# Will this change to a Trainium2 kernel pass its check?

The kernel runs 3 model parts in a row (ast, owsm, falcon3) on the 8 cores of one Trainium2 chip. It is written with Tile and Bass and kept as a source tree under src/, which a build step joins into one file. The check builds it, runs it in the instruction-level simulator with the race detector on, and compares the outputs with a reference. The source before the change passes.

## The change

~~~diff
--- a/src/ast/config.py
+++ b/src/ast/config.py
@@ -2,9 +2,8 @@
 Q, HALF = 320, 40
 ROOT = 256
 Q_TILES = ((0, 120), (120, 120), (240, 80))
-LOADS = [("a0down1", "a1down2"), ("out1", "merge3")]
+LOADS = [("a0down2", "a1down0"), ("in3", "merge3")]
 EXCHANGES = ["scatter_a0A", "scatter_a0B", "a0h", "a0p", "gather_a1a", "gather_a1b", "scatter_a1A", "scatter_a1B", "a1h", "a1p", "y0"]
 TURN_BANKS, OUT_BANKS, BACK_BANKS, UP_BANKS, BIAS_BANK, WARM_BANK = (4, 5), (0, 1), (4, 5), (2, 3, 6, 7), 7, 6
-AHEAD = 3
 WARM_NORM, WARM_GATHER, WARM_SCATTER, WARM_FEED = 10, (5, 9), 4, 5
 
--- a/src/ast/feed.py
+++ b/src/ast/feed.py
@@ -1,52 +1,16 @@
 from concourse import mybir
 from src.ast import norm
-from src.ast.config import AHEAD, BACK_BANKS, FF, KT, LAYERS, OUT_BANKS, TURN_BANKS, UP_BANKS, WARM_FEED
-from src.common import hidden, warm
-from src.common.arena import T
-from src.common.tokens import Part, Product
+from src.ast.config import BACK_BANKS, FF, KT, LAYERS, OUT_BANKS, TURN_BANKS, UP_BANKS, WARM_FEED
+from src.common import warm
+from src.common.feed import Feed
 ACT = mybir.ActivationFunctionType
-TILES = 6
-HT = FF // 128
 def run(s, l, halves, meanwhile, each):
-    nc, a = s.nc, s.a
-    for i, b in enumerate(UP_BANKS):
-        hidden.open_bank(s, b, f"a{l}b_up", 128 * TILES * (i % 2), TILES, lambda lo: s.rows.pick(f"a{l}b_up", T, lo))
-    warm.keep(s, TURN_BANKS[0], WARM_FEED)
-    ready = norm.feed_forward(s, l, halves)
-    arrived, free = s.exchange.pair(f"a{l}h", a["hpeer"][:, 0:KT, :], a["hmine"][:, 0:KT, :], [ready[-1]])
-    s.free.give("hmine", free)
-    meanwhile()
-    gelu = []
     def up(k, m):
         return s.stream.get(f"a{l}up{k // 2}")[:, k % 2, 128 * m:128 * m + 128]
-    s.free.take(s.act, of=["hidt"])
-    for side, (name, marks) in enumerate((("hmine", ready), ("hpeer", [arrived] * KT))):
-        banks = UP_BANKS[2 * side:2 * side + 2]
-        done = hidden.add_banks(s, banks, TILES, up, [a[name][:, k, :] for k in range(KT)], marks)
-        for b, mark in zip(banks, done):
-            s.act.wait(mark)
-            at = TILES * len(gelu)
-            gelu.append(s.act.step(nc.scalar.activation(a["hidt"][:, at:at + TILES, :].rearrange("p m t -> p (m t)"), a.bank(b, T * TILES), ACT.Gelu_apprx_tanh)))
-            s.free.give(b, gelu[-1])
-    s.stream.done(f"a{l}up2", done[-1])
-    s.free.give("hmine", done[-1])
-    s.table("natural_log_exp")
     def down(k):
         w = s.stream.get(f"a{l}down{k // 4}")
         return lambda m: w[:, k % 4, 128 * m:128 * m + 128]
-    product, part = Product(s, OUT_BANKS, BACK_BANKS, KT, f"a{l}b_down"), Part(s, UP_BANKS[:2], KT)
-    s.pe.wait(gelu[0])
-    for k in range(AHEAD):
-        product.add(down(k), a["hidt"][:, k, :])
-    for k in range(HT):
-        s.pe.wait(gelu[2 + k // TILES])
-        part.add(down(k), a["hidt"][:, HT + k, :], last=k == HT - 1)
-    arrived = part.send(f"a{l}p")
-    for k in range(AHEAD, HT - 2):
-        product.add(down(k), a["hidt"][:, k, :])
-    s.pe.wait(arrived)
-    marks = product.finish([(down(k), a["hidt"][:, k, :]) for k in (HT - 2, HT - 1)] + [part.term()], each, last=l == LAYERS - 1)
-    s.stream.done(f"a{l}down2", product.mark)
-    s.free.give("hidt", product.mark)
-    return marks
+    feed = Feed(s, f"a{l}", KT, FF // 128, (UP_BANKS, OUT_BANKS, BACK_BANKS), up, down, (f"a{l}up2", f"a{l}down2"), f"a{l}b_up", f"a{l}b_down")
+    warm.keep(s, TURN_BANKS[0], WARM_FEED)
+    return feed.run(norm.feed_forward(s, l, halves), ACT.Gelu_apprx_tanh, each, l == LAYERS - 1, meanwhile)
 
--- a/src/ast/first.py
+++ b/src/ast/first.py
@@ -80,7 +80,6 @@
     warm.keep(s, 0, 8, s.a["rows"])
     f.stats(0)
     f.stats(1)
-    biases, row = project.biases(s, 0)
     f.centre(0)
     f.turn(0, 0)
     warm.keep(s, 0, 2, s.a["rows"])
@@ -100,6 +99,7 @@
     f.turn(1, 1)
     f.gains(0, range(4, KT))
     f.keys_and_queries(0, range(2, KT))
+    biases, row = project.biases(s, 0)
     f.centre(4)
     f.turn(2, 0)
     f.gains(1)
--- a/src/ast/project.py
+++ b/src/ast/project.py
@@ -6,10 +6,11 @@
 ALU, ACT = mybir.AluOpType, mybir.ActivationFunctionType
 QA, QB, KA, KB = range(4)
 COLUMNS = {QA: ("q", 0), QB: ("q", 128), KA: ("k", 0), KB: ("k", 128)}
+BANKS0 = (6, 7)
 PART = {"q": 0, "k": 192, "v": 384}
 def biases(s, l):
-    _, columns = fold.bias_columns(s, 1, 0, [(f"a{l}b_{n}", lo, [], []) for n, lo in COLUMNS.values()], [s.qrows.ready()], s.act)
-    return columns, fold.value_row(s, 5, f"a{l}b_v", 192, [], [], s.act)[1]
+    _, columns = fold.bias_columns(s, BANKS0[0], 0, [(f"a{l}b_{n}", lo, [], []) for n, lo in COLUMNS.values()], [s.qrows.ready()], s.act)
+    return columns, fold.value_row(s, BANKS0[1], f"a{l}b_v", 192, [], [], s.act)[1]
 def prepare(s, l):
     w = s.stream.get(f"a{l}qkv", s.pe, s.dve)
     norm_bias = [s.cols[0].col16(f"a{l}b_a", k) for k in range(KT)]
--- /dev/null
+++ b/src/common/feed.py
@@ -0,0 +1,44 @@
+from src.common import hidden
+from src.common.arena import T
+from src.common.tokens import Part, Product
+class Feed:
+    def __init__(self, s, name, kt, ht, banks, up, down, used, bias_up, bias_down):
+        self.s, self.name, self.kt, self.ht, (self.up_banks, self.out_banks, self.back_banks) = s, name, kt, ht, banks
+        self.up, self.down, self.used, self.bias_down = up, down, used, bias_down
+        for i, b in enumerate(self.up_banks):
+            hidden.open_bank(s, b, bias_up, 128 * (ht // 2) * (i % 2), ht // 2, lambda lo: s.rows.pick(bias_up, T, lo))
+    def run(self, ready, function, each, last=False, meanwhile=None):
+        s, a, kt, ht, n = self.s, self.s.a, self.kt, self.ht, self.ht // 2
+        s.free.take(s.pool, of=["psend"])
+        arrived, free = s.exchange.pair(self.name + "h", a["hpeer"][:, 0:kt, :], a["hmine"][:, 0:kt, :], ready)
+        s.free.give("hmine", free)
+        if meanwhile:
+            meanwhile()
+        s.free.take(s.act, of=["hidt"])
+        active = []
+        for side, (source, marks) in enumerate((("hmine", ready), ("hpeer", [arrived] * kt))):
+            banks = self.up_banks[2 * side:2 * side + 2]
+            done = hidden.add_banks(s, banks, n, self.up, [a[source][:, k, :] for k in range(kt)], marks)
+            for b, mark in zip(banks, done):
+                s.act.wait(mark)
+                out = a["hidt"][:, n * len(active):n * len(active) + n, :].rearrange("p m t -> p (m t)")
+                active.append(s.act.step(s.nc.scalar.activation(out, a.bank(b, T * n), function)))
+                s.free.give(b, active[-1])
+        s.stream.done(self.used[0], done[-1])
+        s.free.give("hmine", done[-1])
+        s.table("natural_log_exp")
+        product, part = Product(s, self.out_banks, self.back_banks, kt, self.bias_down), Part(s, self.up_banks[:2], kt)
+        s.pe.wait(active[0])
+        product.add(self.down(0), a["hidt"][:, 0, :])
+        for k in range(ht):
+            s.pe.wait(active[2 + k // n])
+            part.add(self.down(k), a["hidt"][:, ht + k, :], last=k == ht - 1)
+        arrived = part.send(self.name + "p")
+        for k in range(1, ht - 2):
+            product.add(self.down(k), a["hidt"][:, k, :])
+        s.pe.wait(arrived)
+        marks = product.finish([(self.down(k), a["hidt"][:, k, :]) for k in (ht - 2, ht - 1)] + [part.term()], each, last)
+        s.stream.done(self.used[1], product.mark)
+        s.free.give("hidt", product.mark)
+        return marks
+
--- a/src/falcon3/norm.py
+++ b/src/falcon3/norm.py
@@ -7,6 +7,7 @@
 W = XT // PIECES
 def send(s, after):
     nc, a, y, act = s.nc, s.a, s.a["y_bf"][0:T], s.act
+    s.free.take(act, of=["psend"])
     for h in range(2):
         act.wait(after[h])
         mark = act.step(nc.scalar.activation(a["u32"][0:T, 512 * h:512 * h + 512], y[:, 512 * h:512 * h + 512], ACT.Square, accum_out=norm.col(s, SUM + 2 * h)))
--- a/src/main.py
+++ b/src/main.py
@@ -5,6 +5,7 @@
     for n in "qkv":
         spec |= {f"ast_w_{n}": (None, None, QUAD), f"ast_b_{n}": (None, QUAD), f"owsm_w_{n}": (None, ALL), f"owsm_b_{n}": (ALL,)}
     spec |= {"ast_w_up": (None, None, "hbm"), "ast_b_up": (None, "hbm"), "ast_w_down": (None, "hbm", None)}
+    spec |= {"owsm_w_mup": (None, "hbm"), "owsm_b_mup": ("hbm",), "owsm_w_mdown": ("hbm", None)}
     return spec | {"falcon3_w_gate": (None, ALL), "falcon3_w_up": (None, ALL), "falcon3_w_down": (ALL, None)}
 def tile_stack_ast_owsm_falcon3_kernel(tc, ins, outs):
     schedule.run(tc, ins, outs)
--- a/src/owsm/config.py
+++ b/src/owsm/config.py
@@ -1,8 +1,8 @@
-D, KT, XT = 1024, 8, 6
+D, KT, XT, FF = 1024, 8, 6, 1024
 TAPS, MERGE_TAPS = 5, 3
 WIN, EDGE = 82, 3
-LOADS = ("mdown0", "up1")
-EXCHANGES = ["gather_oa", "gather_ob", "edges", "scatter_o"]
+LOADS = ("mdown1", "fdown0")
+EXCHANGES = ["gather_oa", "gather_ob", "edges", "scatter_o", "oh", "op"]
 TURN_BANKS, UNIT_BANKS, GATE_BANKS, UNIT_TURN_BANKS, BIAS_BANK = (4, 5), (2, 3), (0, 1), (6, 7), 7
 CONV_BANKS, LOC_BANKS, ATT_BANKS, MERGE_BANKS = (0, 1), (2, 3), (4, 5), ((6, 7), (0, 1))
 FLIP_BANKS = (2, 3)
--- a/src/owsm/merge.py
+++ b/src/owsm/merge.py
@@ -24,19 +24,18 @@
             s.free.give(b, done)
             copied |= {8 * h + k: done for k in range(k0, k0 + n)}
     s.dve.wait(x_ready)
-    return tail(s, "merge", a["merged"], copied, [8 * h + k for h in ORDER for k in range(8)], lambda b, mark: norm.stat(s, b, a["x"][0:T, 512 * b:512 * b + 512], mark))
-def tail(s, weights, lhs, ready, order, each, last=False):
-    product, terms = Product(s, SUM_BANKS, BACK_BANKS, KT, "b_" + weights), []
+    product, terms = Product(s, SUM_BANKS, BACK_BANKS, KT, "b_merge"), []
+    order = [8 * h + k for h in ORDER for k in range(8)]
     for i, k in enumerate(order):
-        s.pe.wait(ready[k])
-        w, rhs = s.stream.get(f"{weights}{k // 4}"), lhs[:, k, :]
+        s.pe.wait(copied[k])
+        w, rhs = s.stream.get(f"merge{k // 4}"), a["merged"][:, k, :]
         if i < 12:
             mm = product.add(lambda m: w[:, k % 4, 128 * m:128 * m + 128], rhs)
             if k % 4 == 3:
-                s.stream.done(f"{weights}{k // 4}", s.pe.step(mm))
+                s.stream.done(f"merge{k // 4}", s.pe.step(mm))
         else:
             terms.append((lambda m, w=w, k=k: w[:, k % 4, 128 * m:128 * m + 128], rhs))
-    marks = product.finish(terms, each, last)
-    s.stream.done(f"{weights}{order[-1] // 4}", product.mark)
+    marks = product.finish(terms, lambda b, mark: norm.stat(s, b, a["x"][0:T, 512 * b:512 * b + 512], mark))
+    s.stream.done(f"merge{order[-1] // 4}", product.mark)
     return marks
 
--- a/src/owsm/mlp.py
+++ b/src/owsm/mlp.py
@@ -1,8 +1,8 @@
 from concourse import mybir
-from src.common import hidden, norm, warm
+from src.common import norm, warm
 from src.common.arena import T
-from src.owsm import merge
-from src.owsm.config import D, KT, TURN_BANKS, UP_BANKS, WARM_BANK, WARM_MLP
+from src.common.feed import Feed
+from src.owsm.config import BACK_BANKS, D, FF, KT, SUM_BANKS, TURN_BANKS, UP_BANKS, WARM_BANK, WARM_MLP
 ALU, ACT = mybir.AluOpType, mybir.ActivationFunctionType
 def normed(s, halves):
     nc, a, x = s.nc, s.a, s.a["x"][0:T]
@@ -24,20 +24,12 @@
     s.table("silu")
     return marks
 def run(s, halves):
-    nc, a = s.nc, s.a
-    for i, b in enumerate(UP_BANKS):
-        hidden.open_bank(s, b, "b_mup", 512 * i, 4, lambda lo: s.rows.pick("b_mup", T, lo))
+    def up(k, m):
+        return s.stream.get(f"mup{k // 4}")[:, k % 4, 128 * m:128 * m + 128]
+    def down(k):
+        w = s.stream.get(f"mdown{k // 4}")
+        return lambda m: w[:, k % 4, 128 * m:128 * m + 128]
+    feed = Feed(s, "o", KT, FF // 128, (UP_BANKS, SUM_BANKS, BACK_BANKS), up, down, ("mup1", "mdown1"), "b_mup", "b_mdown")
     warm.keep(s, WARM_BANK, WARM_MLP)
-    ready = normed(s, halves)
-    marks = hidden.add_banks(s, UP_BANKS, 4, lambda k, m: s.stream.get(f"mup{k // 2}")[:, k % 2, 128 * m:128 * m + 128], [a["hmine"][:, k, :] for k in range(KT)], ready)
-    s.stream.done("mup3", marks[-1])
-    s.free.take(s.act, of=["hidt"])
-    silu = {}
-    for i, b in enumerate(UP_BANKS):
-        s.act.wait(marks[i])
-        done = s.act.step(nc.scalar.activation(a["hidt"][:, 4 * i:4 * i + 4, :].rearrange("p m t -> p (m t)"), a.bank(b, 320), ACT.Silu))
-        s.free.give(b, done)
-        silu |= {4 * i + m: done for m in range(4)}
-    s.table("natural_log_exp")
-    return [mark for mark, _ in merge.tail(s, "mdown", a["hidt"], silu, range(16), lambda b, mark: None, last=True)]
+    return [mark for mark, _ in feed.run(normed(s, halves), ACT.Silu, lambda b, mark: None, last=True)]
 
--- a/src/owsm/plan.py
+++ b/src/owsm/plan.py
@@ -7,8 +7,8 @@
 def pieces(ins):
     qkv = [((ALL, i), ins["owsm_w_" + n][:, :].rearrange("(k p) n -> p k n", p=128)) for i, n in enumerate("qkv")]
     return ([Piece("oqkv", [128, 3, 8, 128], qkv, late=True)] + matrix(ins, "in", "in", 256, range(4)) + matrix(ins, "out", "out", 512, range(2))
-            + matrix(ins, "oo", "o", 512, range(2)) + matrix(ins, "merge", "merge", 512, (2, 3, 0, 1)) + matrix(ins, "mup", "mup", 256, range(4))
-            + matrix(ins, "mdown", "mdown", 512, range(4)))
+            + matrix(ins, "oo", "o", 512, range(2)) + matrix(ins, "merge", "merge", 512, (2, 3, 0, 1)) + matrix(ins, "mup", "mup", 512, range(2))
+            + matrix(ins, "mdown", "mdown", 512, range(2)))
 def rows(ins):
     out, r = [], 8
     for n in ("in", "mup", "o", "out", "merge", "mdown"):
~~~

## Review

The change moves the feed-forward block into a shared class, splits the OWSM MLP across a pair of cores, adds psend takes and moves the bias sums of layer 0. Which files does src/ hold, and how long is the list?

~~~text
$ wc -l src/*
    1 src/NAME
   34 src/ast/attend.py
    9 src/ast/config.py
   51 src/ast/feed.py
  115 src/ast/first.py
   16 src/ast/layer.py
   39 src/ast/norm.py
   16 src/ast/output.py
   24 src/ast/plan.py
   86 src/ast/project.py
  206 src/build.py
   56 src/common/arena.py
   96 src/common/attention.py
   15 src/common/consts.py
   30 src/common/exchange.py
   36 src/common/fold.py
   18 src/common/hidden.py
   36 src/common/norm.py
   43 src/common/order.py
   12 src/common/section.py
   43 src/common/setup.py
   17 src/common/state.py
   48 src/common/stream.py
   72 src/common/tokens.py
   56 src/common/vectors.py
    8 src/common/warm.py
    7 src/falcon3/config.py
   52 src/falcon3/down.py
   33 src/falcon3/hidden.py
   47 src/falcon3/norm.py
    9 src/falcon3/plan.py
   10 src/main.py
   26 src/owsm/attend.py
   10 src/owsm/config.py
   32 src/owsm/edges.py
   26 src/owsm/layer.py
   29 src/owsm/local.py
   41 src/owsm/merge.py
   42 src/owsm/mlp.py
   49 src/owsm/norm.py
   17 src/owsm/output.py
   27 src/owsm/plan.py
   21 src/owsm/positions.py
   78 src/owsm/project.py
   10 src/owsm/taps.py
   48 src/owsm/unit.py
   84 src/schedule.py
 1881 total
~~~

The list shows 47 entries, 1881 lines in total; src/common/arena.py holds 56 lines. Which byte ranges does that file give to psend, hidt, hmine, hpeer and their neighbours?

~~~text
$ cat -n src/common/arena.py | sed -n '1,56p'
1	from concourse import mybir
2	BF, F32 = mybir.dt.bfloat16, mybir.dt.float32
3	BASE, END = 16512, 229344
4	P, T, C = 128, 80, 8
5	def size(shape, dtype):
6	    n = 1
7	    for d in shape[1:]:
8	        n *= d
9	    return -(-n * (2 if dtype == BF else 4) // 32) * 32
10	def plan(entries, at):
11	    out = {}
12	    for name, shape, dtype in entries:
13	        out[name] = (at, shape, dtype)
14	        at += size(shape, dtype)
15	    return out, at
16	FIXED, AT = plan([
17	    ("ident", [P, P], BF), ("flip", [P, P], BF), ("cols", [P, 384], F32), ("cols16", [P, 32], BF), ("rows", [P, 1024], BF), ("qrows", [P, 640], BF),
18	    ("stats", [P, 64], F32), ("small", [P, 64], F32), ("roots", [P, 16], BF), ("rootb", [P, 2, 320], BF), ("biases", [P, 16], F32), ("x", [P, 1024], F32), ("y_bf", [P, 1024], BF),
19	    ("xhat", [P, 1024], BF), ("xmine", [P, 8 * T], BF), ("hmine", [P, 8, T], BF), ("yt", [P, 8, T], BF), ("hall", [P, C, 6 * T], BF), ("send", [P, 672], BF),
20	    ("hpeer", [P, 8, T], BF), ("precv", [P, 8, T], BF), ("recv", [P, C * 84], BF), ("vrow", [P, 192], BF), ("hidt", [P, 24, T], BF), ("spare", [P, 640], BF),
21	], BASE)
22	ATTEND, ATTEND_END = plan([
23	    ("hallk", [P, 6, C * T], BF), ("qt", [P, 2, 640], BF), ("kt", [P, 2, 640], BF), ("v", [P, 5, 192], BF), ("prob", [P, 3, 640], BF), ("probt", [P, 2, 5, P], BF),
24	], AT)
25	OWSM, OWSM_END = plan([
26	    ("hloc", [P, 8, T], BF), ("aext", [P, 8, 82], BF), ("uext", [P, 8, 86], BF), ("edge", [P, 2, 40], BF), ("edges", [P, 10, 2, 40], BF),
27	    ("valid", [P, 96], BF), ("pick", [P, 2, 96], BF), ("gated", [P, 8, 82], BF), ("pair", [P, 16, 82], BF), ("merged", [P, 16, T], BF),
28	    ("taps", [P, 40, P], BF), ("mtaps", [P, 48, P], BF),
29	], ATTEND_END)
30	OVER = [
31	    plan([("raw", [P, 2, P], F32)], FIXED["hidt"][0]), plan([("u32", [P, 1024], F32)], FIXED["hidt"][0]), plan([("biased", [P, 2, 640], F32)], FIXED["hidt"][0]),
32	    plan([("mixn", [P, 672], BF)], FIXED["send"][0]), plan([("psend", [P, 8, T], BF)], FIXED["spare"][0]), plan([("toeplitz", [P, 2, 1152], BF)], OWSM["pair"][0]), plan([("hankel", [P, 2, 1152], BF)], OWSM["mtaps"][0] + 7680),
33	    plan([("stage", [P, 3, P], BF)], OWSM["gated"][0]), plan([("xall", [P, 5, 768], BF)], OWSM["pair"][0]), plan([("xhats", [P, 5, 768], BF)], ATTEND["v"][0]),
34	    plan([("fall", [P, C, 8 * T], BF), ("fh", [P, 16, 96], BF), ("fsilu", [P, 2, 384], F32), ("fhid", [P, 8, 96], BF)], ATTEND["hallk"][0]),
35	    plan([("fpart", [P, 2048], BF), ("fgot", [P, C, 256], BF), ("fres", [P, 256], BF), ("ffin", [P, 256], BF), ("fout", [P, C, 256], BF)], OWSM["taps"][0]),
36	]
37	RING = OWSM_END
38	PLAN = FIXED | ATTEND | OWSM
39	for over, _ in OVER:
40	    PLAN = PLAN | over
41	assert FIXED["hidt"][0] + size([P, 1280], F32) <= AT and OVER[-2][1] <= ATTEND_END and OVER[-1][1] <= OWSM_END
42	class Arena:
43	    def __init__(self, tc):
44	        self.nc = tc.nc
45	        self.slab = self.nc.alloc_sbuf_tensor("arena", [P, (END - self.nc.sbuf_base) // 2 - 64], BF)
46	        self.psum = self.nc.alloc_psum_tensor("banks", [P, 8, 512], F32)
47	        self.t = {name: self.nc.alloc_sbuf_tensor_at(name, shape, dtype, offset=at) for name, (at, shape, dtype) in PLAN.items()}
48	        self.touched = {}
49	    def __getitem__(self, name):
50	        return self.touch(self.t[name])
51	    def touch(self, tensor):
52	        return self.touched.setdefault(tensor.name, tensor)
53	    def bank(self, b, width, n=1):
54	        return self.psum[:, b:b + n, 0:width] if n > 1 else self.psum[:, b, 0:width]
55	    def bank_bf(self, b, width):
56	        return self.psum[:, b, 0:width // 2].bitcast(BF)
~~~

The list shows src/common/tokens.py with 72 lines. How do Part and Product use psend, the banks and the waits?

~~~text
$ cat -n src/common/tokens.py | sed -n '1,72p'
1	from concourse import mybir
2	from src.common.arena import T
3	ALU = mybir.AluOpType
4	class Part:
5	    def __init__(self, s, banks, tiles):
6	        self.s, self.banks, self.half, self.fresh = s, banks, tiles // 2, True
7	        s.free.take(s.pe, of=banks)
8	    def add(self, weights, rhs, last=False):
9	        for m in range(2 * self.half):
10	            b, j = divmod(m, self.half)
11	            out = self.s.a.bank(self.banks[b], self.half * T)[:, T * j:T * j + T]
12	            self.mm = self.s.nc.tensor.matmul(out, weights(m), rhs, start=self.fresh and j == 0, stop=last, skip_group_check=True)
13	        self.fresh = False
14	    def send(self, name):
15	        s, n, copied = self.s, self.half, []
16	        mark = s.pe.step(self.mm)
17	        s.free.take(s.dve, s.act, of=["psend"])
18	        for b, line in enumerate((s.dve, s.act)):
19	            line.wait(mark)
20	            copy = s.nc.vector.tensor_copy if line is s.dve else s.nc.scalar.copy
21	            copied.append(line.step(copy(s.a["psend"][:, n * b:n * b + n, :].rearrange("p m t -> p (m t)"), s.a.bank(self.banks[b], n * T))))
22	            s.free.give(self.banks[b], copied[b])
23	        got, sent = s.exchange.pair(name, s.a["precv"][:, 0:2 * n, :], s.a["psend"][:, 0:2 * n, :], copied)
24	        s.free.give("psend", sent)
25	        return got
26	    def term(self):
27	        return (lambda m: self.s.a["ident"][:]), (lambda m: self.s.a["precv"][:, m, :])
28	class Product:
29	    def __init__(self, s, banks, back, tiles, bias):
30	        self.s, self.nc, self.banks, self.back, self.half = s, s.nc, banks, back, tiles // 2
31	        s.pe.wait(s.rows.ready())
32	        s.free.take(s.pe, of=banks)
33	        for m in range(tiles):
34	            self.matmul(m, s.rows.row(bias, 128 * m, 128), s.rows.pick(bias, T), start=m % self.half == 0)
35	    def matmul(self, m, lhsT, rhs, start=False, stop=False):
36	        b, j = divmod(m, self.half)
37	        out = self.s.a.bank(self.banks[b], self.half * T)[:, T * j:T * j + T]
38	        return self.nc.tensor.matmul(out, lhsT, rhs, start=start, stop=stop, skip_group_check=True)
39	    def add(self, weights, rhs):
40	        for m in range(2 * self.half):
41	            mm = self.matmul(m, weights(m), rhs)
42	        return mm
43	    def finish(self, terms, each, last=False):
44	        s, nc, a, w = self.s, self.nc, self.s.a, 128 * self.half
45	        out = a["y_bf"] if last else a["x"]
46	        if last:
47	            s.free.take(s.dve, of=["y_bf"])
48	        copied, done = [], []
49	        s.free.take(s.dve, s.act, of=["yt"])
50	        for b, line in enumerate((s.dve, s.act)):
51	            for m in range(self.half * b, self.half * (b + 1)):
52	                for i, (weights, rhs) in enumerate(terms):
53	                    mm = self.matmul(m, weights(m), rhs(m) if callable(rhs) else rhs, stop=i == len(terms) - 1)
54	            self.mark = s.pe.step(mm)
55	            line.wait(self.mark)
56	            copy = nc.vector.tensor_copy if line is s.dve else nc.scalar.copy
57	            copied.append(line.step(copy(a["yt"][:, self.half * b:self.half * (b + 1), :].rearrange("p m t -> p (m t)"), a.bank(self.banks[b], self.half * T))))
58	            s.free.give(self.banks[b], copied[b])
59	        for b in range(2):
60	            s.pe.wait(copied[b])
61	            s.free.take(s.pe, of=[self.back[b]])
62	            ps = a.bank_bf(self.back[b], w)[0:T]
63	            for j in range(self.half):
64	                mm = nc.tensor.transpose(ps[:, 128 * j:128 * j + 128], a["yt"][:, self.half * b + j, :], a["ident"][:])
65	            turned = s.pe.step(mm)
66	            s.dve.wait(turned)
67	            c = slice(w * b, w * b + w)
68	            added = s.dve.step(nc.vector.tensor_tensor(out[0:T, c], a["x"][0:T, c], ps, ALU.add))
69	            s.free.give(self.back[b], added)
70	            done.append((added, each(b, added)))
71	        s.free.give("yt", turned)
72	        return done
~~~

The arena lines place psend over spare after hidt, u32, raw and biased over hidt, and tokens.py shows both sends and takes. Where do free.take and free.give live, and what do they check?

~~~text
$ cat -n src/common/order.py | sed -n '1,43p'
1	class Line:
2	    def __init__(self, tc, eng, name):
3	        self.eng, self.sem, self.n, self.seen = eng, tc.alloc_semaphore(name), 0, {}
4	    def step(self, inst):
5	        inst.then_inc(self.sem, 1)
6	        self.n += 1
7	        return self, self.n
8	    def last(self):
9	        return self, self.n
10	    def unseen(self, *marks):
11	        out = []
12	        for by, n in marks:
13	            if n > self.seen.get(by, 0):
14	                self.seen[by] = n
15	                out.append((by, n))
16	        return out
17	    def wait(self, *marks):
18	        for by, n in self.unseen(*marks):
19	            self.eng.wait_ge(by.sem, n)
20	class Loads:
21	    def __init__(self, tc, name):
22	        self.sem, self.n = tc.alloc_semaphore(name), 0
23	    def start(self, dma):
24	        dma.then_inc(self.sem, 16)
25	        self.n += 16
26	    def all(self):
27	        return self, self.n
28	class Arrival:
29	    def __init__(self, handle):
30	        self.handle, self.sem, self.n = handle, handle.sem, 0
31	    def add(self, n):
32	        self.n += n
33	        return self, self.n
34	class Credits:
35	    def __init__(self):
36	        self.users = {}
37	    def take(self, *lines, of):
38	        for name in of:
39	            marks = self.users.pop(name, ())
40	            for line in lines:
41	                line.wait(*marks)
42	    def give(self, name, *marks):
43	        self.users[name] = [*self.users.get(name, ()), *marks]
~~~

The arena and tokens lines were shown above; src/common/exchange.py holds 30 lines. Which queues, semaphores and counts does pair use, and what does it return?

~~~text
$ cat -n src/common/exchange.py | sed -n '1,30p'
1	from concourse.replica_groups import get_hbm_peer
2	from src.common.order import Arrival
3	CORES = [list(range(8))]
4	class Exchange:
5	    def __init__(self, s, handle, names):
6	        self.s, self.cc = s, handle
7	        self.got = {n: Arrival(handle.sems[2 * i]) for i, n in enumerate(names)}
8	        self.sent = {n: Arrival(handle.sems[2 * i + 1]) for i, n in enumerate(names)}
9	    def _send(self, name, out, in_, after, how):
10	        nc, got, sent = self.s.nc, self.got[name], self.sent[name]
11	        self.s.pool.wait(*after)
12	        inc = self.cc.remote_dma_broadcast_einops(out, in_, remote_sem=got.handle, local_sem=sent.handle, **how)
13	        return got.add(inc), sent.add(nc.gpsimd.remote_dma_broadcast_local_sem_inc)
14	    def gather(self, name, out, in_, pattern, after):
15	        return self._send(name, out, in_, after, {"repeat": pattern})
16	    def scatter(self, name, out, in_, pattern, after):
17	        return self._send(name, out, in_, after, {"rearrange": pattern})
18	    def pair(self, name, out, in_, after):
19	        g, got, sent = self.s.nc.gpsimd, self.got[name], self.sent[name]
20	        marks = self.s.pool.unseen(*after)
21	        for arm in g.switch_core_id(n=128):
22	            peer = get_hbm_peer(arm.pa)
23	            for by, n in marks:
24	                g.wait_ge(by.sem, n)
25	            g.remote_dma(out, in_, got.sem, sent.sem, pid=peer.peer_pid, routing_id=peer.peer_routing_id, dma_engine_mask=peer.peer_dma_mask)
26	        return got.add(16), sent.add(16)
27	    def left(self, name):
28	        return self.sent[name], self.sent[name].n
29	    def settle(self):
30	        self.s.pool.wait(*[(e, e.n) for e in (*self.sent.values(), *self.got.values()) if e.n])
~~~

EXCHANGES is changed in src/owsm/config.py, and src/schedule.py holds 84 lines. How does the schedule order the sections and use that list?

~~~text
$ cat -n src/schedule.py | sed -n '1,80p'
1	from src.ast import config as ast_config
2	from src.ast import layer as ast_layer
3	from src.ast import norm as ast_norm
4	from src.ast import plan as ast_plan
5	from src.common import setup
6	from src.common.arena import BF, T
7	from src.common.exchange import CORES, Exchange
8	from src.common.section import section
9	from src.common.state import State
10	from src.common.stream import Stream
11	from src.falcon3 import config as falcon_config
12	from src.falcon3 import down, hidden
13	from src.falcon3 import norm as falcon_norm
14	from src.falcon3 import plan as falcon_plan
15	from src.owsm import config as owsm_config
16	from src.owsm import edges
17	from src.owsm import layer as owsm_layer
18	from src.owsm import norm as owsm_norm
19	from src.owsm import plan as owsm_plan
20	from src.owsm import positions
21	from src.owsm import taps
22	class Result:
23	    def __init__(self, s, name, width):
24	        self.s, self.name, self.width = s, name, width
25	        self.rows, self.home = s.nc.dram_tensor(name, [640, width], BF, addr_space="Shared"), s.tc.alloc_semaphore(name + "_home")
26	    def send(self, after):
27	        self.got, gone = self.s.exchange.gather(self.name, self.rows[:, :], self.s.a["y_bf"][0:T, 0:self.width], "R t d -> S (R t) d", after)
28	        self.s.free.give("y_bf", gone)
29	    def arrive(self):
30	        self.s.pool.wait(self.got)
31	        self.s.nc.gpsimd.drain().then_inc(self.home, 1)
32	    def done(self):
33	        return self.home, 1, [self.rows[:, :]]
34	    def store(self, out):
35	        s = self.s
36	        s.nc.sync.dma_start(out=out[:, :], in_=self.rows[:, :], max_dma_last_dim=512, cond=s.core(s.sp) == 0)
37	def ast(s):
38	    x, halves = s.a["x"], setup.begin(s)
39	    clean, made, hankel = [], [], []
40	    def own():
41	        s.dve.wait(s.own)
42	        clean.append(edges.clear(s))
43	    def first():
44	        setup.rest(s)
45	        hankel.append(positions.load(s))
46	    def diagonals(l):
47	        for i, c in enumerate(s.cols[1:] if l == 0 else ()):
48	            c.turn(s.ident, ast_config.TURN_BANKS[i])
49	        made.append(taps.build(s, l, ast_config.LAYERS))
50	    def bias():
51	        s.toeplitz = positions.flip(s, hankel[0])
52	    def nothing():
53	        pass
54	    for l in range(ast_config.LAYERS):
55	        others = [bias if l else first, nothing if l else own, lambda: diagonals(l)]
56	        each = owsm_norm.stats(s) if l == ast_config.LAYERS - 1 else ast_norm.stats(s, s.a["x"])
57	        halves = ast_layer.run(s, l, x, halves, others, each)
58	    return halves, made[-1], clean[0]
59	def run(tc, ins, outs):
60	    s = State(tc, ins, outs)
61	    nc, a = s.nc, s.a
62	    y0, y1 = Result(s, "y0", 768), Result(s, "y1", 1024)
63	    names = ast_config.EXCHANGES + owsm_config.EXCHANGES + falcon_config.EXCHANGES
64	    shared = [a[n][:] for n in ("hall", "recv", "edges", "fall", "fgot", "fout")] + [y0.rows[:, :], y1.rows[:, :]]
65	    with nc.allow_low_precision("bf16 matmul operands"), tc.collective(replica_groups=CORES, shared_outs=shared, sems=2 * len(names)) as handle:
66	        s.exchange = Exchange(s, handle, names)
67	        pieces = ast_plan.pieces(ins) + owsm_plan.pieces(ins) + falcon_plan.pieces(ins)
68	        s.stream = Stream(tc, s.sp, s.pe, a.touch, pieces)
69	        with section(s, "layers", [y0.done()]):
70	            halves, made, clean = ast(s)
71	            mark = owsm_layer.branches(s, *owsm_layer.attention(s, halves, clean, y0), made)
72	            got = falcon_norm.send(s, mark)
73	            s.sp.wait(s.exchange.left("gather_fB"))
74	        y0.store(outs[0])
75	        with section(s, "falcon", [y1.done()]):
76	            hid = hidden.run(s, falcon_norm.gain(s, got), lambda mark: y1.send([mark]))
77	            res = down.residual(s, y1.rows, y1.got)
78	            y1.arrive()
79	            got = down.run(s, hid)
80	        y1.store(outs[1])
~~~

Those lines show that a take pops the marks, that pair waits on the pool and returns two counts, and the section order. Open hazards: psend bytes under u32, early pops, bank order. Who uses these tiles?

~~~text
$ grep -rnE 'psend|"u32"|"biased"|"raw"|"spare"|"hidt"|"hpeer"|"precv"|"hmine"' src
src/common/tokens.py:17:        s.free.take(s.dve, s.act, of=["psend"])
src/common/tokens.py:21:            copied.append(line.step(copy(s.a["psend"][:, n * b:n * b + n, :].rearrange("p m t -> p (m t)"), s.a.bank(self.banks[b], n * T))))
src/common/tokens.py:23:        got, sent = s.exchange.pair(name, s.a["precv"][:, 0:2 * n, :], s.a["psend"][:, 0:2 * n, :], copied)
src/common/tokens.py:24:        s.free.give("psend", sent)
src/common/tokens.py:27:        return (lambda m: self.s.a["ident"][:]), (lambda m: self.s.a["precv"][:, m, :])
src/common/arena.py:19:    ("xhat", [P, 1024], BF), ("xmine", [P, 8 * T], BF), ("hmine", [P, 8, T], BF), ("yt", [P, 8, T], BF), ("hall", [P, C, 6 * T], BF), ("send", [P, 672], BF),
src/common/arena.py:20:    ("hpeer", [P, 8, T], BF), ("precv", [P, 8, T], BF), ("recv", [P, C * 84], BF), ("vrow", [P, 192], BF), ("hidt", [P, 24, T], BF), ("spare", [P, 640], BF),
src/common/arena.py:31:    plan([("raw", [P, 2, P], F32)], FIXED["hidt"][0]), plan([("u32", [P, 1024], F32)], FIXED["hidt"][0]), plan([("biased", [P, 2, 640], F32)], FIXED["hidt"][0]),
src/common/arena.py:32:    plan([("mixn", [P, 672], BF)], FIXED["send"][0]), plan([("psend", [P, 8, T], BF)], FIXED["spare"][0]), plan([("toeplitz", [P, 2, 1152], BF)], OWSM["pair"][0]), plan([("hankel", [P, 2, 1152], BF)], OWSM["mtaps"][0] + 7680),
src/common/arena.py:41:assert FIXED["hidt"][0] + size([P, 1280], F32) <= AT and OVER[-2][1] <= ATTEND_END and OVER[-1][1] <= OWSM_END
src/common/setup.py:17:    ones = s.dve.step(nc.vector.memset(a["raw"][:, 0, :], 1.0))
src/common/consts.py:7:    v.wait(g.step(nc.gpsimd.affine_select(out=a["raw"][:, 1, :], in_=a["raw"][:, 0, :], pattern=pattern, compare_op=ALU.is_equal, fill=0.0, base=base, channel_multiplier=1)))
src/common/consts.py:8:    return v.step(nc.vector.tensor_copy(a[out][:], a["raw"][:, 1, :]))
src/common/attention.py:29:            src, sign = s.a["biased"][0:x.nq, t % 2, :].rearrange("q (i r) -> q i r", i=2), -1.0
src/owsm/mlp.py:11:    s.free.take(s.dve, s.act, of=["hmine"])
src/owsm/mlp.py:17:            out, g, b = a["hmine"][:, 4 * i + k, :], s.cols[1].col("g_m", 4 * i + k), s.cols[1].col("b_m", 4 * i + k)
src/owsm/mlp.py:32:    marks = hidden.add_banks(s, UP_BANKS, 4, lambda k, m: s.stream.get(f"mup{k // 2}")[:, k % 2, 128 * m:128 * m + 128], [a["hmine"][:, k, :] for k in range(KT)], ready)
src/owsm/mlp.py:34:    s.free.take(s.act, of=["hidt"])
src/owsm/mlp.py:38:        done = s.act.step(nc.scalar.activation(a["hidt"][:, 4 * i:4 * i + 4, :].rearrange("p m t -> p (m t)"), a.bank(b, 320), ACT.Silu))
src/owsm/mlp.py:42:    return [mark for mark, _ in merge.tail(s, "mdown", a["hidt"], silu, range(16), lambda b, mark: None, last=True)]
src/owsm/unit.py:9:    s.free.take(s.act, of=["psend"])
src/owsm/unit.py:19:        unit.append(s.act.step(nc.scalar.activation(a["u32"][0:T, 512 * i:512 * i + 512], a.bank(b, 512)[0:T], ACT.Gelu_apprx_tanh)))
src/owsm/unit.py:32:    u = s.a["u32"][0:T]
src/ast/norm.py:31:    s.free.take(s.dve, of=["hmine"])
src/ast/norm.py:37:            marks.append(s.dve.step(nc.vector.tensor_scalar(s.a["hmine"][:, 3 * i + k, :], ps[:, k, :], g, b, ALU.mult, ALU.add)))
src/ast/feed.py:16:    arrived, free = s.exchange.pair(f"a{l}h", a["hpeer"][:, 0:KT, :], a["hmine"][:, 0:KT, :], [ready[-1]])
src/ast/feed.py:17:    s.free.give("hmine", free)
src/ast/feed.py:22:    s.free.take(s.act, of=["hidt"])
src/ast/feed.py:23:    for side, (name, marks) in enumerate((("hmine", ready), ("hpeer", [arrived] * KT))):
src/ast/feed.py:29:            gelu.append(s.act.step(nc.scalar.activation(a["hidt"][:, at:at + TILES, :].rearrange("p m t -> p (m t)"), a.bank(b, T * TILES), ACT.Gelu_apprx_tanh)))
src/ast/feed.py:32:    s.free.give("hmine", done[-1])
src/ast/feed.py:40:        product.add(down(k), a["hidt"][:, k, :])
src/ast/feed.py:43:        part.add(down(k), a["hidt"][:, HT + k, :], last=k == HT - 1)
src/ast/feed.py:46:        product.add(down(k), a["hidt"][:, k, :])
src/ast/feed.py:48:    marks = product.finish([(down(k), a["hidt"][:, k, :]) for k in (HT - 2, HT - 1)] + [part.term()], each, last=l == LAYERS - 1)
src/ast/feed.py:50:    s.free.give("hidt", product.mark)
src/falcon3/norm.py:12:        mark = act.step(nc.scalar.activation(a["u32"][0:T, 512 * h:512 * h + 512], y[:, 512 * h:512 * h + 512], ACT.Square, accum_out=norm.col(s, SUM + 2 * h)))
~~~

The diff sets BANKS0 to 6 and 7 in src/ast/project.py. src/ast/first.py has 115 lines. Which banks and waits lie between the old place and the new place of project.biases?

~~~text
$ cat -n src/ast/first.py | sed -n '56,115p'
56	            (b, ps), gain, bias = self.place(g, k), s.cols[0].col("a0g_a", k), s.cols[0].col("a0b_a", k)
57	            line, out = s.dve if k // 3 >= ON_DVE[g] else s.act, s.a["hallk"][:, k, t:t + 128 * len(GROUPS[g])]
58	            line.wait(self.turned[g], s.cols[0].ready)
59	            if line is s.dve:
60	                self.ready[g, k] = line.step(nc.vector.tensor_scalar(out, ps, gain, bias, ALU.mult, ALU.add))
61	            else:
62	                self.ready[g, k] = line.step(nc.scalar.activation(out, ps, ACT.Identity, bias=bias, scale=gain))
63	            s.free.give(b, self.ready[g, k])
64	    def keys_and_queries(self, g, tiles=range(KT), blocks=BLOCKS):
65	        s, a, pe, w = self.s, self.s.a, self.s.pe, self.s.stream.get("a0qkv")
66	        t, n, (c0, c1) = 128 * GROUPS[g][0], 128 * len(GROUPS[g]), CORES[g]
67	        for k in tiles:
68	            pe.wait(self.ready[g, k])
69	            queries = a["hallk"][:, k, :].rearrange("p (c t) -> p c t", c=C)[:, c0:c1, self.half]
70	            for klo, qlo, kb, qb in blocks:
71	                if k == 0 and g != 1:
72	                    s.free.take(pe, of=[kb + g // 2, *([] if g else [qb])])
73	                out = a.bank(kb + t // 512, 512)[:, t % 512:t % 512 + n]
74	                self.nc.tensor.matmul(out, w[:, k, klo:klo + 128], a["hallk"][:, k, t:t + n], start=k == 0 and g != 1, stop=k == KT - 1, skip_group_check=True)
75	                mm = self.nc.tensor.matmul(a.bank(qb, Q)[:, HALF * c0:HALF * c1], w[:, k, qlo:qlo + 128], queries, start=k == 0 and g == 0, stop=k == KT - 1, skip_group_check=True)
76	        return pe.step(mm)
77	def run(s, landed, meanwhile):
78	    f = First(s, landed)
79	    s.pe.wait(s.zeroed)
80	    warm.keep(s, 0, 8, s.a["rows"])
81	    f.stats(0)
82	    f.stats(1)
83	    biases, row = project.biases(s, 0)
84	    f.centre(0)
85	    f.turn(0, 0)
86	    warm.keep(s, 0, 2, s.a["rows"])
87	    s.cols[0].turn(s.ident, 1)
88	    f.stats(2)
89	    f.centre(1)
90	    f.turn(0, 1)
91	    warm.keep(s, 0, 2, s.a["rows"])
92	    f.gains(0, range(2))
93	    f.stats(3)
94	    f.centre(2)
95	    f.turn(1, 0)
96	    f.gains(0, range(2, 4))
97	    f.keys_and_queries(0, range(2))
98	    f.stats(4)
99	    f.centre(3)
100	    f.turn(1, 1)
101	    f.gains(0, range(4, KT))
102	    f.keys_and_queries(0, range(2, KT))
103	    f.centre(4)
104	    f.turn(2, 0)
105	    f.gains(1)
106	    f.keys_and_queries(1)
107	    f.gains(2)
108	    meanwhile()
109	    marks = []
110	    for block in range(2):
111	        done = f.keys_and_queries(2, blocks=BLOCKS[block:block + 1])
112	        kb = BLOCKS[block][2]
113	        keys = s.a.psum[:, kb:kb + 2, :].rearrange("p b f -> p (b f)")[:, 0:640].rearrange("p (i c) -> p i c", i=1)
114	        marks.append(project.evacuate(s, block, keys, (done, done), biases))
115	    return marks, [row]
~~~

The grep showed u32 taking psend in src/owsm/unit.py line 9, so the OWSM pool take may find no marks; psend and bank hazards stay open. Which banks does First place, take and free in its turns, around the new spot of biases?

~~~text
$ cat -n src/ast/first.py | sed -n '1,56p'
1	import concourse.bass as bass
2	from concourse import mybir
3	from src.ast import project
4	from src.ast.config import BIAS_BANK, D, HALF, KT, Q
5	from src.common import norm, warm
6	from src.common.arena import C, P
7	from src.common.order import Loads
8	ALU, ACT = mybir.AluOpType, mybir.ActivationFunctionType
9	GROUPS = ((0, 1), (2, 3), (4,))
10	CORES = ((0, 3), (3, 6), (6, 8))
11	BANKS = ((6, 7), (1, 5), (6, 7))
12	ON_DVE = (2, 1, 1)
13	BLOCKS = ((192, 0, 0, 2), (320, 128, 4, 3))
14	ROOT = 10
15	def load(s):
16	    x, marks = s.ins["ast_x"][:, :].rearrange("(i p) f -> p i f", p=P), []
17	    for lo, hi in ((0, 1), (1, 3), (3, 5)):
18	        loads = Loads(s.tc, f"x{lo}")
19	        loads.start(s.nc.sync.dma_start(out=s.a["xall"][:, lo:hi], in_=x[:, lo:hi]))
20	        marks += [loads.all()] * (hi - lo)
21	    return marks
22	class First:
23	    def __init__(self, s, landed):
24	        self.s, self.nc, self.landed = s, s.nc, landed
25	        self.root, self.centred, self.turned, self.ready = {}, {}, {}, {}
26	        self.half = bass.ds((s.core(s.pe) % 2) * HALF, HALF)
27	    def col(self, at, n=1):
28	        return self.s.a["stats"][:, at:at + n]
29	    def stats(self, i):
30	        s, nc, v, act = self.s, self.nc, self.s.dve, self.s.act
31	        v.wait(self.landed[i])
32	        for h in range(2):
33	            mark = v.step(nc.vector.bn_stats(s.a["small"][:, 12 * i + 6 * h:12 * i + 6 * h + 6], s.a["xall"][:, i, 384 * h:384 * h + 384]))
34	        v.wait(mark)
35	        act.wait(v.step(nc.vector.bn_aggr(self.col(2 * i, 2), s.a["small"][:, 12 * i:12 * i + 12])))
36	        act.wait(act.step(nc.scalar.activation(self.col(ROOT + i), self.col(2 * i + 1), ACT.Ln, bias=self.col(norm.EPS))))
37	        self.root[i] = act.step(nc.scalar.activation(self.col(ROOT + i), self.col(ROOT + i), ACT.Exp, scale=-0.5))
38	    def centre(self, i):
39	        s, v = self.s, self.s.dve
40	        v.wait(self.root[i])
41	        self.centred[i] = v.step(self.nc.vector.tensor_scalar(s.a["xhats"][:, i], s.a["xall"][:, i], self.col(2 * i), self.col(ROOT + i), ALU.subtract, ALU.mult))
42	    def place(self, g, k):
43	        n = 128 * len(GROUPS[g])
44	        return BANKS[g][k // 3], self.s.a.bank_bf(BANKS[g][k // 3], 1024)[:, n * (k % 3):n * (k % 3) + n]
45	    def turn(self, g, j):
46	        s = self.s
47	        s.pe.wait(self.centred[GROUPS[g][j]])
48	        if j == 0:
49	            s.free.take(s.pe, of=BANKS[g])
50	        for k in range(KT):
51	            mm = self.nc.tensor.transpose(self.place(g, k)[1][:, 128 * j:128 * j + 128], s.a["xhats"][:, GROUPS[g][j], 128 * k:128 * k + 128], s.a["ident"][:])
52	        self.turned[g] = s.pe.step(mm)
53	    def gains(self, g, tiles=range(KT)):
54	        s, nc, t = self.s, self.nc, 128 * GROUPS[g][0]
55	        for k in tiles:
56	            (b, ps), gain, bias = self.place(g, k), s.cols[0].col("a0g_a", k), s.cols[0].col("a0b_a", k)
~~~

First takes banks 6 and 7 in turn and gains frees both before the new spot, so biases finds marks for 6 and 7 there. The diff shows biases calling bias_columns and value_row in fold, with banks 6 and 7 after the change. What does src/common/fold.py take, free and wait on in both functions?

~~~text
$ cat -n src/common/fold.py | sed -n '1,36p'
1	from concourse import mybir
2	ALU = mybir.AluOpType
3	def _copy(s, line, out, ps, used):
4	    line = line or s.dve
5	    line.wait(used)
6	    return line.step((s.nc.scalar.copy if line is s.act else s.nc.vector.tensor_copy)(out, ps))
7	def bias_columns(s, bank, at, columns, after, line=None):
8	    nc, pe, n = s.nc, s.pe, len(columns)
9	    pe.wait(*after)
10	    s.free.take(pe, of=[bank])
11	    ps = s.a.bank(bank, n)
12	    for i, (name, lo, tiles, norm_bias) in enumerate(columns):
13	        mm = nc.tensor.matmul(ps[:, i:i + 1], s.qrows.row(name, lo, 128), s.qrows.pick(name, 1), start=True, stop=not tiles)
14	        for k, w in enumerate(tiles):
15	            mm = nc.tensor.matmul(ps[:, i:i + 1], w, norm_bias[k], start=False, stop=k == len(tiles) - 1)
16	    used = pe.step(mm)
17	    done = _copy(s, line, s.a["biases"][:, at:at + n], ps, used)
18	    s.free.give(bank, done)
19	    return used, done
20	def value_row(s, bank, name, n, tiles, norm_bias, line=None):
21	    nc, pe = s.nc, s.pe
22	    s.free.take(pe, of=[bank])
23	    ps = s.a.bank(bank, n)
24	    mm = nc.tensor.matmul(ps, s.qrows.pick(name, 128), s.qrows.row(name, 0, n), start=True, stop=not tiles)
25	    for k, w in enumerate(tiles):
26	        mm = nc.tensor.matmul(ps, norm_bias[k].broadcast_to([128, 128]), w, start=False, stop=k == len(tiles) - 1)
27	    used = pe.step(mm)
28	    done = _copy(s, line, s.a["vrow"][0:1, 0:n], ps[0:1], used)
29	    s.free.give(bank, done)
30	    return used, done
31	def gains(s, out, w, columns, after):
32	    v = s.dve
33	    v.wait(*after)
34	    for k, c in enumerate(columns):
35	        mark = v.step(s.nc.vector.tensor_scalar(out[:, k], w[:, k], c, None, ALU.mult))
36	    return mark
~~~

The fold lines showed bias_columns waiting on qrows in the PE, a wait that now comes later. Does src/common/setup.py, 43 lines, hold anything that leaned on that early wait?

~~~text
$ cat -n src/common/setup.py | sed -n '1,43p'
1	from src.ast import config as ast_config
2	from src.ast import first
3	from src.ast import plan as ast_plan
4	from src.common import consts, norm
5	import concourse.bass as bass
6	from src.common.arena import T
7	from src.common.order import Loads
8	from src.common.vectors import Columns, Rows
9	from src.falcon3 import plan as falcon_plan
10	from src.owsm import plan as owsm_plan
11	def begin(s):
12	    nc, a, ins = s.nc, s.a, s.ins
13	    landed = first.load(s)
14	    s.table("natural_log_exp")
15	    for c, eps in ((norm.EPS, 1e-5), (norm.EPS6, 1e-6)):
16	        s.act.wait(s.dve.step(nc.vector.memset(a["stats"][:, c:c + 1], eps)))
17	    ones = s.dve.step(nc.vector.memset(a["raw"][:, 0, :], 1.0))
18	    zeroed, s.zeroed = consts.fill(s, s.dve, "qrows"), consts.fill(s, s.dve, "rows")
19	    s.ident = consts.identity(s, ones)
20	    for part in (a["vrow"][:], a["qt"][:, 0, :], a["qt"][:, 1, 0:320], a["kt"][:, 1, :]):
21	        s.filled = s.pool.step(nc.gpsimd.memset(part, 0.0))
22	    s.core(s.pe)
23	    s.pe.wait(s.ident)
24	    s.cols = [Columns(s, s.act, 0, ast_plan.columns(ins), ast_plan.BIAS16)]
25	    s.act.wait(s.filled)
26	    s.qrows = Rows(s, "qrows", s.sp, ast_plan.projection_rows(ins), zeroed)
27	    s.stream.allow("a0qkv")
28	    s.own = Loads(s.tc, "own")
29	    s.own.start(nc.sync.dma_start(out=a["y_bf"][0:T, 0:768], in_=ins["ast_x"][bass.ds(s.core(s.sp) * T, T), :]))
30	    s.stream.allow("a0up2")
31	    return landed
32	def rest(s):
33	    nc, a, ins = s.nc, s.a, s.ins
34	    s.dve.wait(s.filled)
35	    s.flip = consts.flip(s)
36	    s.core(s.pool)
37	    s.pool.wait(s.own.all())
38	    s.own = s.pool.step(nc.gpsimd.tensor_copy(a["x"][0:T, 0:768], a["y_bf"][0:T, 0:768]))
39	    s.free.give("y_bf", s.own)
40	    s.rows = Rows(s, "rows", s.sp, ast_plan.rows(ins) + owsm_plan.rows(ins), s.pe.last())
41	    s.qrows.more(s.sp, owsm_plan.projection_rows(ins))
42	    s.stream.allow(ast_config.LOADS[0][0])
43	    s.cols += [Columns(s, s.sp, 1, owsm_plan.columns(ins) + owsm_plan.taps(ins), owsm_plan.BIAS16, 16), Columns(s, s.sp, 2, owsm_plan.merge_taps(ins) + falcon_plan.columns(ins))]
~~~

rest waits on the last PE step before qrows.more, and biases sits ahead of meanwhile. Open: the pool take now pops a0p's sent mark, so DVE and act rewrite psend with order by the peer's arrival. The psend reuse in layer 1 stays open on the detector's rule, with physical order through the peer. Does the changed kernel pass the check?

## Verdict

1. The change shares Feed, splits the OWSM MLP over a pair, moves the layer 0 biases to banks 6 and 7, and resets LOADS.
2. Banks: first.py gains frees 6 and 7 before biases takes them (fold.py 10, 22), and turn(2, 0) takes them after. qrows.more runs in rest behind the wait on pe.last (setup.py 40), after biases.
3. u32 covers 4096 bytes from hidt, so it reaches 256 bytes of psend. unit.py 9 guards a1p, and the new act take in Falcon's send guards op.
4. hpeer and precv: a core sends oh after its own layer 1 product, which waited for the peer's a1p, issued after the peer read hpeer; op follows oh.
5. Heaviest: Feed's pool take pops a0p's sent mark, so DVE and act rewrite psend in layer 1 without the old local wait. The peer waits for a0p's arrival before finishing its x, and its a1h is waited for by the PE before Part's last product; DVE and act wait on that PE mark. Arrival follows the read. The detector's rule was not read, and it stays open. It likely comes out clean.

Forecast: passes.

## The check

~~~text
tile_stack_ast_owsm_falcon3.py: 46 modules, 1722 lines
Relative error of output 0 in the simulator: 4.427e-03
Relative error of output 1 in the simulator: 5.501e-03
Relative error of output 2 in the simulator: 6.315e-03
1 passed
~~~

## What the pass rests on

The changed kernel passed with relative errors of 4.427e-03, 5.501e-03 and 6.315e-03, so no hazard of the review fired; the pass does not show which wait carries it. The new take of psend in the send function of src/falcon3/norm.py is the one local wait on the read of op ahead of the u32 write. Does the check fail without that line?

The tile u32 starts at hidt and takes 4096 bytes, while hidt takes 3840, so the second Square in Falcon's send overwrites the first 256 bytes of psend. The pair send op reads psend, and its local semaphore mark is what the act take waits for. The marks in after follow the core's own product, which waited for the peer's op, not for the end of its own op. Without the take, the write of u32 on act and the read of psend by op should have no order, and the race detector should report a RaceCondition.

~~~diff
--- a/src/falcon3/norm.py
+++ b/src/falcon3/norm.py
@@ -7,7 +7,6 @@
 W = XT // PIECES
 def send(s, after):
     nc, a, y, act = s.nc, s.a, s.a["y_bf"][0:T], s.act
-    s.free.take(act, of=["psend"])
     for h in range(2):
         act.wait(after[h])
         mark = act.step(nc.scalar.activation(a["u32"][0:T, 512 * h:512 * h + 512], y[:, 512 * h:512 * h + 512], ACT.Square, accum_out=norm.col(s, SUM + 2 * h)))
~~~

A data race: the race detector should stop the run with a RaceCondition between the act write of u32 in Falcon's send and the remote_dma read of psend for op.

~~~text
tile_stack_ast_owsm_falcon3.py: 46 modules, 1721 lines
E   concourse.bass_interp.WorkerRaceCondition: Worker process crashed during simulation: 3 (exit code 1), 4 (exit code 1), 6 (exit code 1)
E   Worker 3 raised bass_rust.RaceCondition: Single-core race (core 2)
E   WRITE(timed_kernel/u32_138) without proper synchronization with prior op READ(timed_kernel/psend_141) that updates collective_33_88 to 16, but this WRITE only waited on collective_33_88 >= 0. The prior op reads the source of core 2's remote-DMA group 17: 1 of 1 directions arrived; core 3 semaphore 140: arrival value 16, this WRITE is ordered after 0 (semaphore values counted in increments since the start of the program). The prior op is SDMA packets on hostgen queue block 1 (after this core's REBASE #1) engines 0,1,2,3,4,5,6,7,8,9,10,11,12,13,14,15 (#17 on engine 0).
E   Prior Instruction I-8351 :  PL RemoteDMAHostgenTriggerAnt wait:S[act]>=159 out=[dt.bfloat16@timed_kernel/precv_114_set:[[640, 128], [1, 640]]] in=[dt.bfloat16@timed_kernel/psend_141_set:[[640, 128], [1, 640]]] local_sem_update=SyncUpdate(sync_type='semaphore', id=141, ant_name='collective_33_88', update_mode='sem-add-imm', update_value=16, update_reg=None) dma_engine_masks=[65535] alu_ops=[0] n_srcs=[1] n_dsts=[1] dst_core_ids=[7] dst_routing_ids=[0] dst_write_sems=[140] dst_write_sem_names=['collective_32_88'] src_core_ids=[256] src_read_sems=[256] src_read_sem_names=['']  layer=timed_kernel
E   Current Instruction I-8927 : ACT Activation wait:S[dve]>=344 out=[dt.float32@timed_kernel/u32_138_set+512:[[1024, 80], [1, 512]], dt.float32@timed_kernel/stats_100_set+54:[[64, 80], [1, 1]]] in=[dt.bfloat16@timed_kernel/y_bf_106_set+512:[[1024, 80], [1, 512]], 0, 1, 0] func=ActivationFunctionType.Square  update:S[act]++1 layer=timed_kernel
E   Prior READ AP: PhysicalAccessPattern(ap=[[640, 128], [1, 640]], offset=0, dtype=dt.bfloat16, dynamic_ap_info=None, memref='timed_kernel/psend_141', memsetref='timed_kernel/psend_141_set', shape_register=None, bass_ap=None)
E   Current WRITE AP: PhysicalAccessPattern(ap=[[1024, 80], [1, 512]], offset=512, dtype=dt.float32, dynamic_ap_info=None, memref='timed_kernel/u32_138', memsetref='timed_kernel/u32_138_set', shape_register=None, bass_ap=None)
E   Shadow view of prior READ:2171
E   Shadow view of current WRITE:1632
E   Prior Instruction Traceback:
E     File "test_sim_stack_ast_owsm_falcon3.py", line 1161, in test_tile_stack_ast_owsm_falcon3
E       _rtest()
E     File "test_sim_stack_ast_owsm_falcon3.py", line 867, in test_tile_stack_ast_owsm_falcon3
E       _ret = tile_stack_ast_owsm_falcon3_kernel(tc, ins, outs)
E     File "src/main.py:11, in tile_stack_ast_owsm_falcon3_kernel
E       schedule__run(tc, ins, outs)
E     File "src/schedule.py:71, in schedule__run
E       mark = owsm_layer__branches(s, *owsm_layer__attention(s, halves, clean, y0), made)
E     File "src/owsm/layer.py:26, in owsm_layer__branches
E       return owsm_mlp__run(s, owsm_merge__run(s, att, loc, x_ready))
E     File "src/owsm/mlp.py:34, in owsm_mlp__run
E       return [mark for mark, _ in feed.run(owsm_mlp__normed(s, halves), owsm_mlp__ACT.Silu, lambda b, mark: None, last=True)]
E     File "src/common/feed.py:36, in run
E       arrived = part.send(self.name + "p")
E     File "src/common/tokens.py:23, in send
E       got, sent = s.exchange.pair(name, s.a["precv"][:, 0:2 * n, :], s.a["psend"][:, 0:2 * n, :], copied)
E     File "src/common/exchange.py:25, in pair
E       g.remote_dma(out, in_, got.sem, sent.sem, pid=peer.peer_pid, routing_id=peer.peer_routing_id, dma_engine_mask=peer.peer_dma_mask)
E   Current Instruction Traceback:
E     File "test_sim_stack_ast_owsm_falcon3.py", line 1161, in test_tile_stack_ast_owsm_falcon3
E       _rtest()
E     File "test_sim_stack_ast_owsm_falcon3.py", line 867, in test_tile_stack_ast_owsm_falcon3
E       _ret = tile_stack_ast_owsm_falcon3_kernel(tc, ins, outs)
E     File "src/main.py:11, in tile_stack_ast_owsm_falcon3_kernel
E       schedule__run(tc, ins, outs)
E     File "src/schedule.py:72, in schedule__run
E       got = falcon3_norm__send(s, mark)
E     File "src/falcon3/norm.py:12, in falcon3_norm__send
E       mark = act.step(nc.scalar.activation(a["u32"][0:common_arena__T, 512 * h:512 * h + 512], y[:, 512 * h:512 * h + 512], falcon3_norm__ACT.Square, accum_out=common_norm__col(s, falcon3_norm__SUM + 2 * h)))
E   caused by RuntimeError: in instruction I-8927: OpDebugInfo(OpDebugInfoData { op_name: None, tensorizer_id: None, filename: Some("tile_stack_ast_owsm_falcon3.py"), lineno: Some(1167), bass_funcname: Some("falcon3_norm__send"), kernel_name: Some("test_tile_stack_ast_owsm_falcon3:timed_kernel"), 
E   (The other workers' errors are in this exception's `raised`, and on stderr.)
1 failed
~~~

## Why

In src/common/arena.py u32 and hidt start at the same byte; u32 holds 4096 bytes and hidt 3840, and psend starts where hidt ends, so u32 also covers the first 256 bytes of psend. The new send op reads psend. In the changed src/falcon3/norm.py, act takes psend, thus waiting on op's local semaphore, before Square writes u32. With that take removed, the run failed with a RaceCondition between the u32 write and op's psend read; with it, the check passed. The runs do not isolate the layer 1 reuse of psend, where Feed's pool take pops a0p's mark before Part.send, nor the new LOADS and the moved biases. In the source before and in the version that passed, act waited for the local semaphore of the latest psend send before writing u32; without that wait for op, the check failed.

Read before the verdict: src/common/arena.py:1-56, src/common/tokens.py:1-72, src/common/order.py:1-43, src/common/exchange.py:1-30, src/schedule.py:1-80, src/ast/first.py:56-115, src/ast/first.py:1-56, src/common/fold.py:1-36, src/common/setup.py:1-43.
